# Will this change to a Trainium2 kernel pass its check?

The kernel runs 3 model parts in a row (olmo, olmoed, whisper) on the 8 cores of one Trainium2 chip. It is written with Tile and Bass and kept as a source tree under src/, which a build step joins into one file. The check builds it, runs it in the instruction-level simulator with the race detector on, and compares the outputs with a reference. The source before the change passes.

## The change

~~~diff
--- a/src/olmo/ffn.py
+++ b/src/olmo/ffn.py
@@ -43,15 +43,15 @@
     weight = lambda m: k.wd[m // 2][:, m % 2, 512 * n : 512 * (n + 1)]
     contract(k, ps[:], hidden, weight, ms, ms[0] == 0, ms[-1] == FT - 1)
 def down_copy(k, ps, i, n, copy):
-    last = copy(k.part[i][n][:], ps[:])
+    copy(k.part[i][n][:], ps[:])
     k.ex.send(k.part_all[i][:, 512 * n : 512 * (n + 1)], k.part[i][n][:], f"part{i}", rearrange="R (S t) f -> S (R t) f")
-    return last
 def down_by_arrival(k, i, banks, copies):
     ps = [k.bank(b, [P, 512], F32, "dn") for b in banks]
     for q in range(FT // 2):
         for n in range(4):
             down_sum(k, ps[n], i, n, range(2 * q, 2 * q + 2))
-    return [down_copy(k, ps[n], i, n, copies[n]) for n in range(4)][-1]
+    for n in range(4):
+        down_copy(k, ps[n], i, n, copies[n])
 def down_units(k, i, banks, copies):
     def half(n, h):
         k.fill.flush()
--- a/src/olmo/final.py
+++ b/src/olmo/final.py
@@ -16,5 +16,5 @@
     tot = k.bank(bank, [P, 1], F32, "ft")
     k.nc.tensor.matmul(tot[:], k.blk[:], st[:, 0:1], start=True, stop=True)
     inv_rms(k, st[:, 1:2], tot[:], EPS, 1.0 / D)
-    return k.nc.vector.scalar_tensor_tensor(out=out, in0=t, scalar=st[:, 1:2], in1=k.late[:, i, :], op0=ALU.mult, op1=ALU.add)
+    k.nc.vector.scalar_tensor_tensor(out=out, in0=t, scalar=st[:, 1:2], in1=k.late[:, i, :], op0=ALU.mult, op1=ALU.add)
 
--- a/src/olmo/plan.py
+++ b/src/olmo/plan.py
@@ -31,7 +31,7 @@
     sets=("ssq0", "ssq1", "mix0", "mix1"),
     reuse={
         "y0": "ssq0", "sums": "ssq0", "rows1": "ssq0", "y1": "ssq1", "part1": "ssq1",
-        "part0": "mix0", "parts": "mix0", "x": "mix1", "x2": "mix1",
+        "part0": "mix0", "parts": "mix0", "hidden": "mix0", "x": "mix1", "x2": "mix1",
     },
 )
 def flat(t):
--- a/src/olmo/stages.py
+++ b/src/olmo/stages.py
@@ -120,17 +120,18 @@
 def first_sums(k):
     k.tile("late", [P, 4, CW], F32, area="over", at=24)
     k.part = [[k.tile(f"part{i}_{n}", [P, 512], area="over", at=12 + 4 * i + n) for n in range(4)] for i in range(NT)]
-    sent = down_by_arrival(k, 0, (0, 1, 2, 3), copies(k, "ADAD"))
+    down_by_arrival(k, 0, (0, 1, 2, 3), copies(k, "ADAD"))
     k.ex.arrive("part0")
-    return sent
+    return k.ex.let_go(*(t[0:1, 0:1] for t in k.part[0]))
 def first_rows(k, next_x):
     gate_up(k, 1, range(6, 10))
     square_rows(k, fold_partials(k, 0, 1), 0)
     own_sums(k, 0, 0)
     own_rows(k, 0)
     gate_up(k, 1, (10,))
-    sent = norm_and_add(k, 0, 2, k.tile("rows0", [P, CW])[:])
+    norm_and_add(k, 0, 2, k.tile("rows0", [P, CW])[:])
     rows_to_all(k, k.rows0[:], next_x)
+    sent = k.ex.let_go(k.rows0[0:1, 0:1])
     gate_up(k, 1, range(11, 14))
     k.nc.scalar.preload_act_table_set("silu_and_others")
     finish_hidden(k, 1, range(14, KT))
--- a/src/olmoed/experts.py
+++ b/src/olmoed/experts.py
@@ -25,7 +25,7 @@
     sum_squares(k, k.rstd2[:], k.x2, k.tile("sq_junk2", [T, D], area="tail")[:])
     inv_rms(k, k.rstd2[:], k.rstd2[:], EPS, 1.0 / D)
     nc.scalar.preload_act_table_set("silu_and_others")
-    nc.scalar.copy(out=k.tile("x2_cols", [T, DT], area="late")[:], in_=k.x2[:, of_member(k, DT, TEAM)])
+    nc.scalar.copy(out=k.tile("x2_cols", [T, DT], area="cols")[:], in_=k.x2[:, of_member(k, DT, TEAM)])
 def gate_up_half(k, c, wait=0):
     for n, (ps, name) in enumerate(((k.ps_g, "w_gate"), (k.ps_u, "w_up"))):
         if n:
--- a/src/olmoed/loads.py
+++ b/src/olmoed/loads.py
@@ -1,7 +1,6 @@
 from src.common.rope import angle_load
 from src.common.stream import Load, as_row
 from src.olmoed.config import D, DC, DT, F, HL, KT, X, XC, XT
-DEPTH = 4
 def small_load(k):
     ins = k.ins
     k.maps("w", "wd")
--- a/src/olmoed/plan.py
+++ b/src/olmoed/plan.py
@@ -14,23 +14,21 @@
     "rows": Span("turn", 20, 4),
     "hidden": Span("turn", 0, 12, over=("xT",)),
     "over_a": Span("turn", 12, over=("junk", "rows")),
+    "over_c": Span("turn", 0, 12, over=("xT", "hidden")),
     "tail": Span("turn", 12, over=("junk", "rows", "over_a")),
     "x": Span("rest", 0, 4),
-    "over_c": Span("rest", 4, 8),
     "slots": Span("rest", 22.5, 3.5),
     "out": Span("rest", 26, 4),
-    "over_b": Span("rest", 26, over=("out",)),
-    "late": Span("rest", 26, over=("out", "over_b")),
+    "over_b": Span("rest", 26, 12.75, over=("out",)),
+    "late": Span("rest", 26, 12.75, over=("out", "over_b")),
+    "cols": Span("rest", 38.75, 1),
 }
 TURN = (0, 1, 2, 3, 4)
 BANK = {"warm": 5, "sums0": 6, "sums1": 7}
 def receive(k, before):
     k.st_every = before.ssq_all[0]
     k.parts, k.x2, k.x2_tile = flat(before.y_all1), flat(before.mix_all0), before.mix_all0
+    k.hid_all = k.parts.rearrange("p (r f) -> p r f", r=TEAM)
 OVERFLOW = Phase("over_c", {"over_every": ([128, CORES, F],)}, sets=("over",))
-HIDDEN = Phase(
-    "hidden",
-    {"hid_all": ([128, TEAM, F],), "halves": ([T, CORES, DT],)},
-    sets=("hidden", "y"),
-)
+SUMS = Phase("hidden", {"halves": ([T, CORES, DT],)}, sets=("y",))
 
--- a/src/olmoed/stages.py
+++ b/src/olmoed/stages.py
@@ -6,7 +6,7 @@
 from src.olmoed.config import DC, F, T
 from src.olmoed.constants import own_tokens, spread_expert_gain, spread_gates, spread_input_gain
 from src.olmoed.experts import exchange_hidden, gate_up_half, gather_tokens, hidden, token_rms
-from src.olmoed.loads import DEPTH, down_loads
+from src.olmoed.loads import down_loads
 from src.olmoed.outproj import send_partial_rows, send_residual_rows
 from src.olmoed.qkv import input_rms, project, transpose_x
 from src.olmoed.routing import assign_slots, count_tokens, slot_scales, slots_on_partitions
@@ -52,7 +52,7 @@
     k.ps_g, k.ps_u = k.turn([128, F]), k.turn([128, F])
     k.ps_last = [k.turn([128, F // 2]) for _ in range(2)]
     gate_up_half(k, 0)
-    k.stream(down_loads(k), depth=DEPTH)
+    k.stream(down_loads(k))
     slot_scales(k)
     gate_up_half(k, 1, wait=WAIT_UP)
     hidden(k)
--- a/src/schedule.py
+++ b/src/schedule.py
@@ -21,7 +21,6 @@
     run_olmoed(olmo, olmoed, whisper)
     run_whisper(whisper)
 def run_olmo(olmo, olmoed):
-    load = lambda loads: olmoed.stream(loads, depth=olmoed_loads.DEPTH)
     with olmo.ex.phase(olmo_plan.PHASE, [*olmo_plan.PHASE.tiles(olmo), olmoed.x]):
         olmo_stages.start(olmo)
         olmo_stages.queries_and_keys(olmo)
@@ -31,25 +30,25 @@
         olmoed_constants(olmoed)
         olmoed.stream([olmoed_loads.small_load(olmoed)])
         olmo_stages.hidden(olmo)
-        olmo_stages.first_sums(olmo)
-        load(olmoed_loads.attention_loads(olmoed))
-        olmo_stages.first_rows(olmo, olmoed.x)
-        load(olmoed_loads.expert_loads(olmoed))
+        sent = olmo_stages.first_sums(olmo)
+        loads = olmoed_loads.attention_loads(olmoed)
+        olmoed.stream(loads[:5], behind=sent)
+        sent = olmo_stages.first_rows(olmo, olmoed.x)
+        olmoed.stream(loads[5:] + olmoed_loads.expert_loads(olmoed), behind=sent)
         olmoed.fill = olmo.fill
         olmoed_plan.receive(olmoed, olmo)
         olmoed_stages.prepare(olmoed)
         olmoed_stages.attention(olmoed)
         olmoed_stages.partial_rows(olmoed)
-        load(olmoed_loads.late_expert_loads(olmoed))
+        olmoed.stream(olmoed_loads.late_expert_loads(olmoed))
         olmoed_stages.finished_rows(olmoed)
         store(olmo, olmo.out[0:P, :], olmoed.x[:])
         olmo_stages.last_rows(olmo)
+        olmoed_stages.experts(olmoed)
 def run_olmoed(olmo, olmoed, whisper):
-    shared = olmoed_plan.HIDDEN.tiles(olmoed)
+    store_slots(olmo, olmo.out[P:, :], olmo.out_all)
     overflow(olmoed)
-    with olmoed.ex.phase(olmoed_plan.HIDDEN, shared):
-        olmoed_stages.experts(olmoed)
-        store_slots(olmo, olmo.out[P:, :], olmo.out_all)
+    with olmoed.ex.phase(olmoed_plan.SUMS, olmoed_plan.SUMS.tiles(olmoed)):
         masks_on_pool(whisper)
         vector_tiles(whisper)
         whisper.stream(whisper_loads.first_loads(whisper))
~~~

## Review

The change puts x2_cols in a new area cols, moves the area over_c, makes hid_all a view of k.parts, replaces the phase HIDDEN by SUMS and adds calls of let_go with behind=. Which files define let_go and behind, and where are let_go, behind and phase used?

~~~text
$ grep -rnE 'let_go|behind|\.phase\(|def arrive|def send|hid_all|DEPTH|depth=|over_every' src
src/olmoed/stages.py:9:from src.olmoed.loads import DEPTH, down_loads
src/olmoed/stages.py:55:    k.stream(down_loads(k), depth=DEPTH)
src/olmoed/down.py:40:    blocks = [k.hid_all[:, TEAM - 1, 128 * i + s.start : 128 * (i + 1)] for i in range(4)]
src/olmoed/down.py:51:    hid = k.hid_all[:, r, 128 * i + CAP * x : 128 * i + CAP * (x + 1)]
src/olmoed/experts.py:60:    k.nc.scalar.copy(out=k.hid_all[:, of_member(k, 1, TEAM)], in_=src.unsqueeze(1))
src/olmoed/experts.py:61:    k.ex.to_team(k.hid_all, src, "hidden", TEAM)
src/olmoed/overflow.py:26:        with k.ex.phase(OVERFLOW, shared):
src/olmoed/overflow.py:27:            k.ex.swap(k.over_every[:], hidT[:].rearrange("p k t -> p (k t)"), "over", repeat=GATHER)
src/olmoed/overflow.py:29:            out=team[:].rearrange("p r k t -> p r (k t)"), in_=k.over_every[:, of_team(k, TEAM, TEAM)]
src/olmoed/plan.py:30:OVERFLOW = Phase("over_c", {"over_every": ([128, CORES, F],)}, sets=("over",))
src/olmoed/plan.py:33:    {"hid_all": ([128, TEAM, F],), "halves": ([T, CORES, DT],)},
src/olmoed/outproj.py:4:def send_partial_rows(k):
src/olmoed/outproj.py:9:def send_residual_rows(k):
src/olmoed/attention.py:18:def send_row_sums(k):
src/olmoed/loads.py:4:DEPTH = 4
src/whisper/stages.py:37:    k.stream(query_loads(k), behind=k.gates["mix"])
src/whisper/stages.py:43:    k.stream(value_loads(k), behind=k.gates["ln_c"])
src/whisper/stages.py:46:    k.stream(down_loads(k), behind=k.gates["maxima"])
src/whisper/mlp.py:31:def send_partials(k, hid):
src/schedule.py:24:    load = lambda loads: olmoed.stream(loads, depth=olmoed_loads.DEPTH)
src/schedule.py:25:    with olmo.ex.phase(olmo_plan.PHASE, [*olmo_plan.PHASE.tiles(olmo), olmoed.x]):
src/schedule.py:50:    with olmoed.ex.phase(olmoed_plan.HIDDEN, shared):
src/schedule.py:59:    whisper.stream(whisper_loads.input_loads(whisper), behind=arrived)
src/schedule.py:62:    with whisper.ex.phase(whisper_plan.PHASE, whisper_stages.receive_buffers(whisper)):
src/common/stream.py:22:    def __call__(self, loads, *, behind=None, depth=LANES, name="loads"):
src/common/stream.py:24:        gate = behind if isinstance(behind, tuple) else None
src/common/stream.py:39:        if behind is not gate:
src/common/stream.py:40:            follow(self.tc, section, behind, "loads behind an exchange")
src/common/exchange.py:38:    def send(self, dst, src, name, **pattern):
src/common/exchange.py:43:    def arrive(self, name):
src/common/exchange.py:49:    def let_go(self, *places):
src/common/norms.py:8:def send_sums(k, ps, row, sums, every, name):
src/olmo/stages.py:15:from src.olmo.plan import DEPTH, receive_again
src/olmo/stages.py:48:    k.stream([*k.value_loads, *o_loads(k), *k.gu_loads[:2]], behind=sent, depth=DEPTH)
src/olmo/stages.py:73:    k.stream(k.gu_loads[2:4], behind=k.ex.let_go(k.mixT[0][0:1, 0, 0:1]), depth=DEPTH)
src/olmo/stages.py:96:    k.stream([*k.gu_loads[4:], *k.down_loads], behind=k.ex.let_go(k.ys[0][0:1, 0:1]), depth=DEPTH)
src/olmo/plan.py:43:DEPTH = 4
src/olmo/attention.py:48:def send_mix(k, i):
src/olmo/loads.py:6:from src.olmo.plan import DEPTH
src/olmo/loads.py:23:    k.stream([x_loads[0], *small, *w_loads[:4], x_loads[1]], depth=DEPTH + len(small))
(41 lines in all)
~~~

let_go and phase are defined in src/common/exchange.py; phase is used in src/schedule.py and src/olmoed/overflow.py, let_go in the olmo stages. The listing does not show reuse. How does exchange.py build phases, semaphores and reuse?

~~~text
$ cat -n src/common/exchange.py | sed -n '1,80p'
1	from contextlib import contextmanager
2	from typing import NamedTuple
3	import concourse.bass as bass
4	from src.common.isa import BF, CHIP, CORES, ENG
5	from src.common.route import ALL_ENGINES, ARMS, PORTS, Core, port_rows
6	GATHER = "R p f -> S p R f"
7	GATHER_ROWS = "R p f -> S (R p) f"
8	class Phase(NamedTuple):
9	    area: str
10	    buffers: dict
11	    sets: tuple
12	    reuse: dict = {}
13	    def tiles(self, k):
14	        return [k.tile(name, shape, *(dtype or (BF,)), area=self.area) for name, (shape, *dtype) in self.buffers.items()]
15	class Exchange:
16	    def __init__(self, tc):
17	        self.tc, self.cc, self.phases = tc, None, 0
18	    @contextmanager
19	    def phase(self, phase, shared):
20	        self.phases += 1
21	        with self.tc.collective(replica_groups=CHIP, shared_outs=[t[:] for t in shared], sems=len(phase.sets)) as self.cc:
22	            self.sems, self.reuse = dict(zip(phase.sets, self.cc.sems)), phase.reuse
23	            self.sent, self.opened, self.arrived, self.counts = {}, {}, {}, {}
24	            yield
25	    def _sem(self, name):
26	        own = self.reuse.get(name, name)
27	        if name not in self.opened:
28	            before = [n for n in self.opened if self.reuse.get(n, n) == own]
29	            between = lambda n: self.opened[n] > self.arrived[before[-1]] and n in self.arrived
30	            assert not before or any(between(n) for n in self.sent if n not in before), f"{name}: semaphore of {before[-1]} in use"
31	            self.opened[name] = len(self.opened) + len(self.arrived)
32	        return self.sems[own]
33	    def _await(self, name, inc, dsts):
34	        sem = self._sem(name)
35	        self.cc.wait_inc(sem, inc, acquire=dsts)
36	        self.arrived[name] = len(self.opened) + len(self.arrived)
37	        self.counts[name] = inc + max((n for other, n in self.counts.items() if self._sem(other) is sem), default=0)
38	    def send(self, dst, src, name, **pattern):
39	        assert name not in self.arrived, f"{name} has arrived"
40	        sem, (incs, dsts) = self._sem(name), self.sent.setdefault(name, ([], []))
41	        incs.append(self.cc.remote_dma_broadcast_einops(dst, src, remote_sem=sem, **pattern))
42	        dsts.append(dst)
43	    def arrive(self, name):
44	        incs, dsts = self.sent[name]
45	        self._await(name, sum(incs), dsts)
46	    def swap(self, dst, src, name, **pattern):
47	        self.send(dst, src, name, **pattern)
48	        self.arrive(name)
49	    def let_go(self, *places):
50	        return [self.tc.nc.gpsimd.tensor_copy(place, place) for place in places][-1]
51	    def gate(self, name):
52	        assert self.phases == 1, "only the first phase starts at 0"
53	        return self._sem(name).sem, self.counts[name]
54	    def _arms(self):
55	        for arm in self.tc.SwitchCoreId(engines=[ENG.Pool], n=ARMS):
56	            yield Core(arm)
57	    def to_rank0(self, slots, name):
58	        sem = self._sem(name)
59	        for core in self._arms():
60	            if core.rank:
61	                to, slot = core.peer(0), slots[:, core.rank, :]
62	                self.cc.remote_dma(slot, slots[:, 0, :], remote_sem=sem, pid=to.pid, routing_id=to.rid, dma_engine_mask=to.mask)
63	            else:
64	                total = sum(core.mask(r, 0).bit_count() for r in range(1, CORES))
65	                self.cc.wait_inc(sem, total, acquire=[slots[:, 1:, :]])
66	    def to_pair(self, moves, name, acquire):
67	        sem, share = self._sem(name), PORTS // len(moves)
68	        for core in self._arms():
69	            assert core.peer(core.rank ^ 1).mask == ALL_ENGINES
70	            dsts = [core.dst(core.rank ^ 1, dst, sem) for dst, _ in moves]
71	            masks = [((1 << share) - 1) << (share * i) for i in range(len(moves))]
72	            self.cc.remote_dma_fused([
73	                bass.RemoteDMATransfer(dma_engine_mask=mask, srcs=[bass.Src(src)], dsts=[dst])
74	                for mask, dst, (_, src) in zip(masks, dsts, moves)
75	            ])
76	        self._await(name, PORTS, acquire)
77	    def to_team(self, every, src, name, team):
78	        sem, busy = self._sem(name), 4
79	        for core in self._arms():
80	            me, pieces = core.rank % team, [[] for _ in range(PORTS)]
~~~

Phase gives one semaphore per name in sets and _sem asserts on reuse. In what order does src/schedule.py run stages and phases?

~~~text
$ cat -n src/schedule.py | sed -n '1,80p'
1	from src.common.handover import add_halves, store, store_slots, sums_to_all
2	from src.common.isa import P
3	from src.olmo import plan as olmo_plan
4	from src.olmo import stages as olmo_stages
5	from src.olmo.config import D
6	from src.olmoed import loads as olmoed_loads
7	from src.olmoed import plan as olmoed_plan
8	from src.olmoed import stages as olmoed_stages
9	from src.olmoed.constants import constants as olmoed_constants
10	from src.olmoed.down import down
11	from src.olmoed.overflow import overflow
12	from src.whisper import loads as whisper_loads
13	from src.whisper import plan as whisper_plan
14	from src.whisper import stages as whisper_stages
15	from src.whisper.masks import masks_on_pool
16	from src.whisper.vectors import vector_tiles
17	def run(olmo, olmoed, whisper):
18	    for k in (olmoed, whisper):
19	        k.tile("x", [P, D], area="x")
20	    run_olmo(olmo, olmoed)
21	    run_olmoed(olmo, olmoed, whisper)
22	    run_whisper(whisper)
23	def run_olmo(olmo, olmoed):
24	    load = lambda loads: olmoed.stream(loads, depth=olmoed_loads.DEPTH)
25	    with olmo.ex.phase(olmo_plan.PHASE, [*olmo_plan.PHASE.tiles(olmo), olmoed.x]):
26	        olmo_stages.start(olmo)
27	        olmo_stages.queries_and_keys(olmo)
28	        olmo_stages.attention(olmo)
29	        olmo_stages.second_attention(olmo)
30	        olmo_stages.output_projection(olmo)
31	        olmoed_constants(olmoed)
32	        olmoed.stream([olmoed_loads.small_load(olmoed)])
33	        olmo_stages.hidden(olmo)
34	        olmo_stages.first_sums(olmo)
35	        load(olmoed_loads.attention_loads(olmoed))
36	        olmo_stages.first_rows(olmo, olmoed.x)
37	        load(olmoed_loads.expert_loads(olmoed))
38	        olmoed.fill = olmo.fill
39	        olmoed_plan.receive(olmoed, olmo)
40	        olmoed_stages.prepare(olmoed)
41	        olmoed_stages.attention(olmoed)
42	        olmoed_stages.partial_rows(olmoed)
43	        load(olmoed_loads.late_expert_loads(olmoed))
44	        olmoed_stages.finished_rows(olmoed)
45	        store(olmo, olmo.out[0:P, :], olmoed.x[:])
46	        olmo_stages.last_rows(olmo)
47	def run_olmoed(olmo, olmoed, whisper):
48	    shared = olmoed_plan.HIDDEN.tiles(olmoed)
49	    overflow(olmoed)
50	    with olmoed.ex.phase(olmoed_plan.HIDDEN, shared):
51	        olmoed_stages.experts(olmoed)
52	        store_slots(olmo, olmo.out[P:, :], olmo.out_all)
53	        masks_on_pool(whisper)
54	        vector_tiles(whisper)
55	        whisper.stream(whisper_loads.first_loads(whisper))
56	        down(olmoed)
57	        sums_to_all(olmoed, olmoed.y, olmoed.halves)
58	    arrived = add_halves(olmoed, olmoed.halves, whisper.x)
59	    whisper.stream(whisper_loads.input_loads(whisper), behind=arrived)
60	    store(olmoed, olmoed.out[:, :], whisper.x[:])
61	def run_whisper(whisper):
62	    with whisper.ex.phase(whisper_plan.PHASE, whisper_stages.receive_buffers(whisper)):
63	        whisper_stages.start(whisper)
64	        whisper_stages.self_attention_half(whisper)
65	        whisper_stages.cross_attention_half(whisper)
66	        whisper_stages.last_half(whisper)
67	    store(whisper, whisper.out[:, :], whisper.recf[:].rearrange("t r c -> t (r c)"), whisper.nc.sync)
~~~

Exchange phases draw their semaphore names from the plans. What areas, names and reuse does src/olmo/plan.py hold before the change, and what does the semaphore group mix0 serve?

~~~text
$ cat -n src/olmo/plan.py | sed -n '1,60p'
1	from src.common.arena import Span
2	from src.common.exchange import Phase
3	from src.common.isa import BF, CORES, F32, P
4	from src.olmo.config import CW, H, YW
5	AREAS = {
6	    "gate_up": Span("low"),
7	    "attn": Span("mid", 0, 12),
8	    "down": Span("mid", over=("attn",)),
9	    "x": Span("high", 0, 8),
10	    "xT": Span("high", 8, 8),
11	    "rope": Span("high", 16, 14),
12	    "rows": Span("high", 30, 2),
13	    "over": Span("turn"),
14	    "const": Span("const", 4.5, 1.25),
15	    "recv": Span("rest", 4, 18.5),
16	    "small": Span("rest", 30),
17	}
18	GU_BANKS = ((0, 1, 2, 3), (4, 5, 6, 7))
19	PHASE = Phase(
20	    "recv",
21	    {
22	        "y_all0": ([P, CORES, YW], F32),
23	        "y_all1": ([P, CORES, YW], F32),
24	        "y_own0": ([P, YW], F32),
25	        "y_own1": ([P, YW], F32),
26	        "ssq_all0": ([2 * CORES, P], F32),
27	        "ssq_all1": ([2 * CORES, P], F32),
28	        "mix_all0": ([P, CORES, H, P],),
29	        "mix_all1": ([P, CORES, H, P],),
30	    },
31	    sets=("ssq0", "ssq1", "mix0", "mix1"),
32	    reuse={
33	        "y0": "ssq0", "sums": "ssq0", "rows1": "ssq0", "y1": "ssq1", "part1": "ssq1",
34	        "part0": "mix0", "parts": "mix0", "x": "mix1", "x2": "mix1",
35	    },
36	)
37	def flat(t):
38	    t = t[:].rearrange("p r c -> p (r c)").bitcast(BF) if len(t.shape) == 3 else t[:].rearrange("p r h t -> p (r h t)")
39	    return t[:, 0 : CORES * CW]
40	def receive_again(k):
41	    k.part_all = [flat(k.mix_all0), flat(k.y_all0)]
42	    k.out_all = k.mix_all1[:].rearrange("p r h t -> p r (h t)")
43	DEPTH = 4
~~~

hid_all becomes a view of k.parts, the old y_all1. Where does experts.py write and send it, and where does it write x2_cols?

~~~text
$ cat -n src/olmoed/experts.py | sed -n '1,70p'
1	from src.common.isa import AF, ALU, BF, F32, bcast_mid
2	from src.common.norms import inv_rms, sum_squares
3	from src.common.order import Pipeline
4	from src.common.place import of_member
5	from src.common.products import copies, keep_warm, transposed
6	from src.olmoed.config import CAP, D, DT, EPS, F, T, TEAM, XC
7	def gathered(k, n, i, rhs, ps):
8	    b, j = divmod(4 * n + i, 2)
9	    return k.nc.tensor.matmul(ps, lhsT=k.x2[:, 256 * b + j : 256 * (b + 1) : 2], rhs=rhs, start=True, stop=True)
10	def gather_tokens(k):
11	    k.hT = [k.tile(f"hT{n}", [128, 4, XC * CAP], area="late") for n in range(4)]
12	    banks = [k.turn([128, 4, 128]) for _ in range(4)]
13	    with Pipeline(k, "gather", "filled", "emptied") as p:
14	        for n in range(4):
15	            for i in range(4):
16	                mm = gathered(k, n, i, k.take[:], banks[n][:, i])
17	            p.signal("filled", mm)
18	            p.wait(k.nc.vector, "filled")
19	            gain = bcast_mid(k.gm[:, 4 * n : 4 * n + 4], 128)
20	            out = k.nc.vector.tensor_tensor(out=k.hT[n][:], in0=banks[n][:], in1=gain, op=ALU.mult)
21	            p.signal("emptied", out, [k.hT[n], banks[n], *([k.x2_tile, k.take, k.gm] if n == 3 else ())])
22	def token_rms(k):
23	    nc = k.nc
24	    k.tile("rstd2", [T, 1], F32, "slots")
25	    sum_squares(k, k.rstd2[:], k.x2, k.tile("sq_junk2", [T, D], area="tail")[:])
26	    inv_rms(k, k.rstd2[:], k.rstd2[:], EPS, 1.0 / D)
27	    nc.scalar.preload_act_table_set("silu_and_others")
28	    nc.scalar.copy(out=k.tile("x2_cols", [T, DT], area="late")[:], in_=k.x2[:, of_member(k, DT, TEAM)])
29	def gate_up_half(k, c, wait=0):
30	    for n, (ps, name) in enumerate(((k.ps_g, "w_gate"), (k.ps_u, "w_up"))):
31	        if n:
32	            keep_warm(k, wait, "warm")
33	        alone = [(j, XC - 1, h) for h in range(2) for j in range(8)] if n and c else []
34	        order = [(j, e, h) for j in range(8) for e in range(XC) for h in range(2)]
35	        for j, e, h in [x for x in order if x not in alone] + alone:
36	            s, split = slice(CAP * e, CAP * (e + 1)), n == 1 and e == XC - 1
37	            if h and not split:
38	                continue
39	            cols = slice(F // 2 * h, F // 2 * (h + 1)) if split else slice(0, F)
40	            k.nc.tensor.matmul(
41	                (k.ps_last[h] if split else ps)[s, :],
42	                lhsT=k.hT[2 * c + j // 4][:, j % 4, s], rhs=k.w[name, e, c, j // 2][:, j % 2, cols],
43	                start=(c == 0 and j == 0), stop=(c == 1 and j == 7),
44	            )
45	def hidden(k):
46	    nc = k.nc
47	    act, hid = k.tile("act", [128, F], F32, "late"), k.tile("hid", [128, F], area="late")
48	    nc.scalar.activation(out=act[:], in_=k.ps_g[:], func=AF.Silu, scale=k.r_slot[:])
49	    most, last = slice(0, CAP * (XC - 1)), slice(CAP * (XC - 1), CAP * XC)
50	    left, right = slice(0, F // 2), slice(F // 2, F)
51	    for rows, cols, ps in ((most, slice(0, F), k.ps_u), (last, left, k.ps_last[0]), (last, right, k.ps_last[1])):
52	        nc.vector.scalar_tensor_tensor(
53	            out=hid[rows, cols], in0=ps[rows], scalar=k.gr_slot[rows], in1=act[rows, cols], op0=ALU.mult, op1=ALU.mult
54	        )
55	    k.tile("hidT", [128, 4, 128], area="late")
56	    for n, copy in enumerate(copies(k, "DA")):
57	        transposed(k, k.hidT[:, 2 * n : 2 * n + 2], k.turn([128, 2, 128], BF), [hid[:, 256 * n + i : 256 * (n + 1) : 2] for i in range(2)], copy)
58	def exchange_hidden(k):
59	    src = k.hidT[:].rearrange("p k c -> p (k c)")
60	    k.nc.scalar.copy(out=k.hid_all[:, of_member(k, 1, TEAM)], in_=src.unsqueeze(1))
61	    k.ex.to_team(k.hid_all, src, "hidden", TEAM)
~~~

overflow now runs between the first phase and the phase SUMS and opens its own phase at line 26. Which tiles does overflow.py allocate and where?

~~~text
$ cat -n src/olmoed/overflow.py | sed -n '1,80p'
1	from src.common.exchange import GATHER
2	from src.common.isa import AF, ALU, BF, F32, bcast_mid
3	from src.common.norms import inv_rms, sum_squares
4	from src.common.place import of_team
5	from src.common.products import contract, transposed
6	from src.common.stream import by_partition
7	from src.olmoed.config import CAP, D, DT, EPS, F, KT, T, TEAM, XC, XT
8	from src.olmoed.experts import gathered
9	from src.olmoed.plan import OVERFLOW
10	def overflow(k):
11	    nc = k.nc
12	    k.tile("over", [T, DT], area="slots")
13	    nc.gpsimd.memset(k.over[:], 0.0)
14	    most = nc.values_load(k.top_count[0:1, 0:1], min_val=0, max_val=T)
15	    with k.tc.If(most > CAP):
16	        overflow_body(k)
17	    nc.scalar.preload_act_table_set("natural_log_exp_and_others")
18	def overflow_body(k):
19	    token_inputs(k)
20	    stage = [k.tile(f"over_w{i}", [128, 8, F], area="over_a") for i in range(2)]
21	    team = k.tile("over_team", [128, TEAM, 4, T], area="over_a")
22	    shared = OVERFLOW.tiles(k)
23	    ps = k.bank("sums0", [T, DT], name="ps_y")
24	    for e in range(XC):
25	        hidT = hidden_rows(k, e, stage)
26	        with k.ex.phase(OVERFLOW, shared):
27	            k.ex.swap(k.over_every[:], hidT[:].rearrange("p k t -> p (k t)"), "over", repeat=GATHER)
28	        k.nc.scalar.copy(
29	            out=team[:].rearrange("p r k t -> p r (k t)"), in_=k.over_every[:, of_team(k, TEAM, TEAM)]
30	        )
31	        for r in range(TEAM):
32	            w = stage[r % 2][:, 0:4]
33	            k.stream.now(w, by_partition(k.ins["w_down"][XC * r + e]), k.nc.scalar)
34	            edges = (e == 0 and r == 0, e == XC - 1 and r == TEAM - 1)
35	            contract(k, ps[:], lambda i: team[:, r, i], lambda i: w[:, i], range(4), *edges)
36	    k.nc.vector.tensor_copy(out=k.over[:], in_=ps[:])
37	def token_inputs(k):
38	    nc = k.nc
39	    hT = k.tile("over_hT", [128, KT, T], area="over_b")
40	    for n in range(4):
41	        ps, ks = k.turn([128, 4, T]), slice(4 * n, 4 * n + 4)
42	        for i in range(4):
43	            gathered(k, n, i, k.c.ident[:], ps[:, i])
44	        nc.vector.tensor_tensor(out=hT[:, ks], in0=ps[:], in1=bcast_mid(k.gm[:, ks], T), op=ALU.mult)
45	    rstd = k.tile("over_rstd", [T, 1], F32, "over_b")
46	    sum_squares(k, rstd[:], k.x2, k.tile("over_junk", [T, D], area="over_b")[:])
47	    inv_rms(k, rstd[:], rstd[:], EPS, 1.0 / D)
48	    gate = k.tile("over_gate", [T, XC], F32, "over_b")
49	    nc.vector.scalar_tensor_tensor(
50	        out=gate[:], in0=k.slot[:, XT:], scalar=float(CAP), in1=k.gates[:, XT:], op0=ALU.is_ge, op1=ALU.mult
51	    )
52	    nc.vector.tensor_scalar(out=gate[:], in0=gate[:], scalar1=rstd[:], scalar2=None, op0=ALU.mult)
53	def hidden_rows(k, e, stage):
54	    nc, pair = k.nc, []
55	    for n in ("w_gate", "w_up"):
56	        ps = k.turn([T, F])
57	        for c, w in enumerate(stage):
58	            src = k.ins[n][e].rearrange("(c i p j) f -> c p i (j f)", c=2, i=4, j=2)[c]
59	            k.stream.now(w[:].rearrange("p (i j) f -> p i (j f)", i=4), src, nc.scalar)
60	            contract(k, ps[:], lambda j: k.over_hT[:, 8 * c + j], lambda j: w[:, j], range(8), c == 0, c == 1)
61	        pair.append(ps)
62	    act, hid = k.tile("over_act", [T, F], F32, "over_b"), k.tile("over_hid", [T, F], area="over_b")
63	    nc.scalar.activation(out=act[:], in_=pair[0][:], func=AF.Silu, scale=k.over_rstd[:])
64	    nc.vector.scalar_tensor_tensor(
65	        out=hid[:], in0=pair[1][:], scalar=k.over_gate[:, e : e + 1], in1=act[:], op0=ALU.mult, op1=ALU.mult
66	    )
67	    hidT = k.tile("over_hidT", [128, 4, T], area="over_b")
68	    transposed(k, hidT[:], k.turn([128, 4, T], BF), [hid[:, i::4] for i in range(4)], nc.vector.tensor_copy)
69	    return hidT
~~~

Hazards that could open: (a) tiles of hidden, over_c, tail, over_a, late, cols placed on shared bytes out of order; (b) hid_all in y_all1 overwritten while parts or out tiles are read; (c) mix0 counted by part0, parts and hidden together. hid_all must stay valid until down. What does src/olmoed/down.py read, and which banks and tiles does it use after overflow?

~~~text
$ cat -n src/olmoed/down.py | sed -n '1,75p'
1	from src.common.isa import BF
2	from src.common.products import copies, transposed
3	from src.olmoed.config import CAP, DT, T, TEAM, XC, XT
4	HALF = DT // 2
5	def down(k):
6	    nc = k.nc
7	    ps_y = [k.bank(f"sums{n}", [T, HALF], name="ps_y") for n in range(2)]
8	    add_to(k, ps_y, k.half_ident[:], k.x2_cols, start=True)
9	    add_to(k, ps_y, k.c.ident[:], k.over)
10	    dns = [k.tile(f"dn{n}", [128, DT], area="late") for n in range(2)]
11	    steps = last_expert_by_token(k)
12	    next(steps)
13	    for r in range(TEAM - 1):
14	        ps = k.turn([128, DT])
15	        for i in range(4):
16	            for x in range(XC):
17	                expert_rows(k, ps[:], r, x, i)
18	        if r == 0:
19	            by_token = next(steps)
20	        (nc.scalar.copy if r % 2 else nc.vector.tensor_copy)(out=dns[r % 2][:], in_=ps[:])
21	        if r:
22	            add_tokens(k, ps_y, r - 1, dns[(r - 1) % 2])
23	    r = TEAM - 1
24	    ps = k.turn([128, DT])
25	    for i in range(4):
26	        for x in range(XC - 1):
27	            expert_rows(k, ps[:], r, x, i)
28	    add_tokens(k, ps_y, r - 1, dns[(r - 1) % 2])
29	    rows, dn = slice(0, CAP * (XC - 1)), dns[r % 2]
30	    nc.vector.tensor_copy(out=dn[rows], in_=ps[rows])
31	    for i in range(4):
32	        add_to(k, ps_y, by_token[:, i], k.wd[XT - 1, i])
33	    add_to(k, ps_y, k.put[rows, r], dn[rows], stop=True)
34	    k.tile("y", [T, DT], area="late")
35	    for n, copy in enumerate(copies(k, "DA")):
36	        copy(out=k.y[:, HALF * n : HALF * (n + 1)], in_=ps_y[n][:])
37	def last_expert_by_token(k):
38	    nc, s = k.nc, slice(CAP * (XC - 1), CAP * XC)
39	    rows = k.tile("last_rows", [128, 4, 128], area="tail")
40	    blocks = [k.hid_all[:, TEAM - 1, 128 * i + s.start : 128 * (i + 1)] for i in range(4)]
41	    transposed(k, rows[s], k.turn([128, 4, 128], BF)[s], blocks, nc.vector.tensor_copy)
42	    yield
43	    ps = k.turn([128, 4, T])
44	    for i in range(4):
45	        nc.tensor.matmul(ps[:, i], lhsT=rows[s, i], rhs=k.put[s, TEAM - 1], start=True, stop=True)
46	    out = k.tile("last_by_token", [128, 4, T], area="tail")
47	    nc.scalar.copy(out=out[:], in_=ps[:])
48	    yield out
49	def expert_rows(k, ps, r, x, i):
50	    s = slice(CAP * x, CAP * (x + 1))
51	    hid = k.hid_all[:, r, 128 * i + CAP * x : 128 * i + CAP * (x + 1)]
52	    k.nc.tensor.matmul(ps[s, :], lhsT=hid, rhs=k.wd[XC * r + x, i], start=(i == 0), stop=(i == 3))
53	def add_tokens(k, ps_y, r, dn):
54	    add_to(k, ps_y, k.put[:, r], dn, stop=(r == TEAM - 1))
55	def add_to(k, ps_y, lhsT, rhs, start=False, stop=False):
56	    for n in range(2):
57	        k.nc.tensor.matmul(ps_y[n][:], lhsT=lhsT, rhs=rhs[:, HALF * n : HALF * (n + 1)], start=start, stop=stop)
~~~

down.py reads hid_all at lines 40 and 51 and x2_cols at line 8, after schedule.py lines 53 to 55 place whisper tiles, so x2_cols at 206.75 KiB and hid_all in recv need a check. Which whisper areas share rest 4 to 22.5 or 38.75 to 39.75?

~~~text
$ cat -n src/whisper/plan.py | sed -n '1,80p'
1	from src.common.arena import Span
2	from src.common.exchange import Phase
3	from src.common.isa import F32
4	from src.whisper.config import COLS, GH, HALF, PAD, T
5	AREAS = {
6	    "early": Span("mid", 0, 64),
7	    "later": Span("low"),
8	    "act": Span("turn", 12),
9	    "act_m": Span("turn", 0, 12),
10	    "x": Span("rest", 0, 4),
11	    "const": Span("rest", 4, 4),
12	    "act_c": Span("rest", 8, 14),
13	    "recv": Span("rest", 22),
14	}
15	EARLY = ("w_k", "w_v", "w_q", "w_ck", "w_cq", "w_o")
16	BANK = {"k0": 0, "k1": 1, "k2": 2, "t0": 3, "S0": 4, "S0a": 4, "S0b": 5, "S1": 6, "S1a": 6, "S1b": 7}
17	PHASE = Phase(
18	    "recv",
19	    {
20	        **{name: ([128, n * (8 * HALF + PAD)],) for name, n in (("recs_f", 3), ("recmA", 1), ("recmB", 2))},
21	        "rec1": ([T, 8, 86], F32),
22	        "mrec": ([T, GH], F32),
23	        "orec": ([128, GH, HALF],),
24	        "rec2": ([T, 8, 86], F32),
25	        "recd0": ([T, 8, COLS // 2],),
26	        "recd1": ([T, 8, COLS // 2],),
27	        "recf": ([T, 8, COLS],),
28	    },
29	    sets=("mix", "x1", "maxima", "outputs", "mixA", "mixB", "x2", "down0", "down1", "rows"),
30	)
31	PLAN = {
32	    "warm0": 6, "warm_a": 3, "qkvw": 4, "e3w": 14, "e4w": 17, "e5w": 2, "ln_m": 4,
33	    "e1": 14, "e2": 18, "ln_c": 3, "cq": 2, "per_pair": 2,
34	    "rescale_at": 5,
35	    "piece": 1280,
36	    "kv_order": "T00 T01 T10 T11 T20 T21 K00 T30 K01 T31 K02 K03 T40 K04 T41 K05 K06 T50 K07 T51 K08 K09 "
37	                "K10 K11 K12 K13 K14 K15 K16 K17 K18 K19 H0 H2 H4 H6 H8 "
38	                "V00 V01 V10 V11 V20 V21 V30 V31 V40 V41 V50 V51",
39	    "v_evac": "AAADDD",
40	}
~~~

Whisper const covers rest 4 to 8 and act_c 8 to 22. Which areas hold vector_tiles?

~~~text
$ grep -rnE 'area|tile\(|^def |^YW|YW =|^(H|CW|F|TEAM|DT|CAP|XC|XT|D|COLS|HALF|GH|KEYS)\b.*=' src/whisper/vectors.py
6:def vector_tiles(k):
7:    k.gb_rows = {t: k.tile("gb_" + t, [2 * len(t), D], area="early") for t in ("a", "cm")}
8:    k.row = {n: k.tile("row_" + n, [1, w], area="early") for n, w in ROWS.items()}
9:    k.nc.vector.memset(k.tile("vbias", [20, 128], area="early")[:], 0.0)
10:def gb_parts(k, t):
13:def row_parts(k, *names):
15:def vbias_parts(k):
26:def gain_bias_rows(k, t, at):
31:def gain_bias_evac(k, t, ps):
32:    gb = k.tile("gbf_" + t, [128, 2 * len(t), KT], F32, "const")
35:def vbias_columns(k, at):
38:    k.nc.vector.tensor_copy(k.tile("vb", [128, 8], F32, "const")[:], ps[:, 0:8])
39:    k.nc.vector.tensor_copy(k.tile("bcv", [128, 12], area="const")[:], ps[:, 8:20])
40:def open_with_bias(k, ps, name):
~~~

Which values in the config file fix the bytes of y_all0 and y_all1?

~~~text
$ grep -rnE '^[A-Z].*=|first_loads|weight_load\(|area=' src/olmo/config.py
2:T = 256
3:NT = T // P
4:D = 2048
5:KT = D // P
6:CW = D // CORES
7:H = 2
8:E = 128
9:F = 1024
10:FT = F // P
11:TOK = P // CORES
12:EPS = 1e-06
13:SM_SCALE = 0.088388348
14:YC = CW // 2
15:YW = YC + 2
~~~

Where do whisper first_loads and input_loads place their tiles?

~~~text
$ cat -n src/whisper/loads.py | sed -n '1,50p'
1	from src.common.stream import Load, by_partition, weight_load
2	from src.whisper.config import COLS, D, HID, KT
3	from src.whisper.plan import EARLY, PLAN
4	from src.whisper.vectors import gb_parts, row_parts, vbias_parts
5	def weight(k, name, piece=None):
6	    return weight_load(k, name, "early" if name in EARLY else "later", piece)
7	def audio(k, tiles, piece=None):
8	    for t in tiles:
9	        k.mem_raw[t] = k.tile(f"mem_raw{t}", [128, D], area="early")
10	    return Load(*((k.mem_raw[t], k.ins["mem"][128 * t:128 * t + 128, :]) for t in tiles), piece=piece)
11	def out_parts(k, name):
12	    src = k.ins[name][:, :].rearrange("(g c) n -> c g n", g=4)
13	    t = k.tile(name, [128, 4, 3, COLS], area="early" if name in EARLY else "later")
14	    k.nc.gpsimd.memset(t[64:128, :, 2, :], 0.0)
15	    cuts = ((t[:, :, 0, :], 0, 128), (t[:, :, 1, :], 128, 256), (t[0:64, :, 2, :], 256, 320))
16	    return [(t, out, src[lo:hi, :, :]) for out, lo, hi in cuts]
17	def first_loads(k):
18	    k.maps("mem_raw")
19	    return [Load(*gb_parts(k, "a"), *row_parts(k, "b_k", "b_v", "b_q", "b_o")), weight(k, "w_k")]
20	def input_loads(k):
21	    return [
22	        weight(k, "w_v"),
23	        weight(k, "w_q"),
24	        Load(*gb_parts(k, "cm"), *row_parts(k, "b_cq", "b_co", "b_down"), *vbias_parts(k)),
25	        weight(k, "w_ck"),
26	        audio(k, (0,)),
27	        audio(k, (1,)),
28	        audio(k, (2,)),
29	        Load(*out_parts(k, "w_o")),
30	        audio(k, (3, 4), piece=PLAN["piece"]),
31	    ]
32	def query_loads(k):
33	    return [audio(k, (5,), piece=PLAN["piece"]), weight(k, "w_cq", piece=PLAN["piece"])]
34	def value_loads(k):
35	    t, src = k.tile("w_up", [128, KT, HID], area="later"), by_partition(k.ins["w_up"])
36	    up = [(t, t[:, i:i + 2, :], src[:, i:i + 2, :]) for i in range(0, KT, 2)]
37	    return [weight(k, "w_cv"), Load(*up, *out_parts(k, "w_co"))]
38	def down_loads(k):
39	    k.w_down = [k.tile(f"w_down{j}", [128, D], area="later") for j in range(5)]
40	    return [Load(*((t, k.ins["w_down"][128 * j:128 * j + 128, :]) for j, t in enumerate(k.w_down)))]
~~~

For hazard b and c, which reads of parts stand before the x2 send, and are they all covered by it?

~~~text
$ cat -n src/olmoed/outproj.py | sed -n '1,40p'
1	from src.common.exchange import GATHER_ROWS
2	from src.common.products import column_blocks, contract
3	from src.olmoed.config import D, HL, STEP, T, TR
4	def send_partial_rows(k):
5	    part = k.tile("part", [T, D], area="out", at=0)
6	    product = lambda ps, cols: contract(k, ps, lambda h: k.mixT[:, h], lambda h: k.w_o[h][:, cols], range(HL))
7	    column_blocks(k, part, 512, "DADA", lambda n: k.turn([T, 512]), product)
8	    k.ex.swap(k.parts, part[:], "parts", rearrange="R (S a) f -> S (R a) f")
9	def send_residual_rows(k):
10	    rows = k.tile("x2_rows", [TR * STEP, D], area="out", at=0)
11	    terms = [(t[:].rearrange("p a i -> p (a i)"), src) for t, src in ((k.own, k.x), (k.rowsel, k.parts))]
12	    product = lambda ps, cols: contract(k, ps, lambda i: terms[i][0], lambda i: terms[i][1][:, cols], range(2))
13	    column_blocks(k, rows, 512, "DADA", lambda n: k.turn([TR * STEP, 512]), product)
14	    k.ex.swap(k.x2, rows[0 : TR * STEP : STEP], "x2", repeat=GATHER_ROWS)
~~~

The order of two sections on one lane was not shown and stays open. Does the check confirm that the changed kernel builds and matches?

## Verdict

1. The change puts hid_all into y_all1, moves over_c to turn 0 to 12 and x2_cols to rest 38.75, runs experts before overflow, merges loads at depth 8 and adds calls of let_go.
2. Bytes: YW is 130 (olmo/config.py 14 to 15), so y_all1 starts at rest 4 KiB + 8*130*4 bytes = 8.0625 KiB. The whisper const area ends at 8 and vector_tiles and first_loads use early or later areas, so hid_all survives until down.py 40 and 51. The cols area follows over_b and late, which end at 26 + 12.75 = 38.75.
3. Peer overwrite of y_all1: outproj.py 11 reads parts before the x2 send at 14, and experts.py 9 makes hidden from x2, so each peer's hidden send follows every core's x2 send.
4. Names on mix0 after the exchange mix0 itself: part0, parts, hidden. The x2 broadcast on mix1 lies between parts and hidden, which also satisfies exchange.py 30.
5. Overflow runs later: over_b covers late tiles that are finished, and x2_cols is outside.
6. Loads: lane reuse across sections was not shown and stays open; whisper's streams already use the default depth, so the risk is likely small.
7. Outcome: likely passes.

Forecast: passes.

## The check

~~~text
tile_stack_olmo_olmoed_whisper.py: 49 modules, 2260 lines
Relative error of output 0 in the simulator: 4.606e-03
Relative error of output 1 in the simulator: 5.824e-03
Relative error of output 2 in the simulator: 6.945e-03
1 passed
~~~

## What the pass rests on

The check passed with all three outputs within 6.945e-03, so the kernel builds and matches. The choice to test is the cols area, which keeps x2_cols off over_b. Which docs lines say what happens when a new tile at an offset shares bytes with one still read later?

~~~text
$ grep -rnE 'waiting for tile slot|deadlocked waiting|offset=N|share bytes|implicit(ly)? release|released tile|after (its )?release' docs
(library or docs, not printed)
~~~

What does the pool stub in lib/concourse/tile_rust.pyi say on offset and release?

~~~text
$ cat -n lib/concourse/tile_rust.pyi | sed -n '108,187p'
(library or docs, not printed)
~~~

Tile offsets have a section of their own in docs/trainium-docs/programming-models/02-tile.md, lines 46 to 65. What does that section say of a tile read after an overlapping tile was written, at the build and in the simulator?

~~~text
$ cat -n docs/trainium-docs/programming-models/02-tile.md | sed -n '44,70p'
(library or docs, not printed)
~~~

The page at line 48 says that tiles placed by hand with offset= may overlap, and that Tile holds back the first write of such a tile until each tile that was written before it on the same bytes has been used for the last time. Does moving x2_cols back to late end in a build deadlock?

The area cols keeps x2_cols (experts.py line 28) off over_b while overflow runs, because down.py line 8 reads it afterwards. In late, hT0 to hT3 take 4 times 1 KiB, so x2_cols would lie at 4 KiB of the area, where overflow's over_junk is written inside the If. That write must wait for the last use of x2_cols, which is traced after the If. The scheduler should find the circular wait and refuse the kernel at the build.

~~~diff
--- a/src/olmoed/experts.py
+++ b/src/olmoed/experts.py
@@ -25,7 +25,7 @@
     sum_squares(k, k.rstd2[:], k.x2, k.tile("sq_junk2", [T, D], area="tail")[:])
     inv_rms(k, k.rstd2[:], k.rstd2[:], EPS, 1.0 / D)
     nc.scalar.preload_act_table_set("silu_and_others")
-    nc.scalar.copy(out=k.tile("x2_cols", [T, DT], area="cols")[:], in_=k.x2[:, of_member(k, DT, TEAM)])
+    nc.scalar.copy(out=k.tile("x2_cols", [T, DT], area="late")[:], in_=k.x2[:, of_member(k, DT, TEAM)])
 def gate_up_half(k, c, wait=0):
     for n, (ps, name) in enumerate(((k.ps_g, "w_gate"), (k.ps_u, "w_up"))):
         if n:
~~~

Likely a deadlock at the build: Tile's scheduler should report a tile slot wait that involves x2_cols and over_junk, or a neighbour of it in over_b, inside the If of overflow, and the 8 cores should never run.

~~~text
tile_stack_olmo_olmoed_whisper.py: 49 modules, 2260 lines
E   concourse.bass_interp.DeadlockException: Deadlock detected!
E   Tile over_junk_3047 (needed by I-3020, BassTileConditionalBlock from src/olmoed/overflow.py:15) is waiting for a slot of tag 'over_junk_202784' of pool 'arena' (bufs=1); live tiles on the bytes of that tag's free slots: x2_cols_2509.
E   If tiles on the same bytes must be live at the same time, give one of them other bytes, for example with offset= or a larger ring window.
Core 0 deadlocked waiting for tile slot over_junk_3047 (space=SB, bytes=524288, tag=Some("over_junk_202784_arena_95")) in I-3020
(cores stuck: [0]; every core's waits and its program are in check.log)
1 failed
~~~

## Why

In src/schedule.py experts now precedes overflow, so x2_cols is written before the If in src/olmoed/overflow.py and read after it, in src/olmoed/down.py line 8. The area cols keeps it off the over_b tiles written inside that If. The try that moved it back to late bears this out: the build ended in a deadlock, with over_junk, needed by the If block, waiting for a slot on bytes where x2_cols was live. The runs do not isolate the other parts: hid_all in y_all1, the shared semaphore mix0, over_c, the merged loads and let_go. To carry away: x2_cols on bytes of over_b held in the old source, where it was written after overflow, and failed once written before overflow and read after it; that new order held with x2_cols in cols.

Read before the verdict: src/common/exchange.py:1-80, src/schedule.py:1-80, src/olmo/plan.py:1-60, src/olmoed/experts.py:1-70, src/olmoed/overflow.py:1-80, src/olmoed/down.py:1-75, src/whisper/plan.py:1-80, src/whisper/loads.py:1-50, src/olmoed/outproj.py:1-40.
